# Will this change to a Trainium2 kernel pass its check?

The kernel runs 3 model parts in a row (sana, mpt1b, qwenmoe) on the 8 cores of one Trainium2 chip. It is written with Tile and Bass and kept as a source tree under src/, which a build step joins into one file. The check builds it, runs it in the instruction-level simulator with the race detector on, and compares the outputs with a reference. The source before the change passes.

## The change

~~~diff
--- a/src/common/section.py
+++ b/src/common/section.py
@@ -6,14 +6,12 @@
             self.used = (*self.used, name)
         return super().__getitem__(name)
 @contextmanager
-def section(k, name, apart=()):
+def section(k, name):
     end = k.sem("done." + name)
     k.buf.used = ()
     done = {(end, 1): []}
     with k.tc.tile_critical(name=name, done=done):
         yield
         k.nc.gpsimd.nop().then_inc(end, 1)
-        done[(end, 1)] += [k.buf[n][:] for n in k.buf.used if n not in apart]
-        for n in apart:
-            done[(k.sem("done." + n), 1)] = [k.buf[n][:]]
+        done[(end, 1)] += [k.buf[n][:] for n in k.buf.used]
 
--- a/src/mpt1b/attend.py
+++ b/src/mpt1b/attend.py
@@ -12,25 +12,27 @@
         nc.tensor.wait_ge(k.free[n % 4], n // 4)
         q, keys = b["m.qkT"][:, h, P * i : P * (i + 1)], b["m.qkT"][:, 2 + h, 0:width]
         nc.tensor.matmul(k.bank[n % 4][:, 0:width], q, keys, start=True, stop=True).then_inc(k.full[n % 4], 1)
+    if i == 0:
+        nc.vector.wait_ge(k.sem("alibi"), 3)
     for h in range(2):
         n, j = SCORE[i] + h, 2 * i + h
-        s, p = b["m.s"][:, h, 0:width], b["m.p"][:, h, 0:width]
-        top, total, inv = (b[x][:, j : j + 1] for x in ("m.max", "m.sum", "m.inv"))
-        if j == 0:
-            nc.vector.wait_ge(k.sem("alibi"), 3)
+        s, p, bias = b["m.s"][:, h, 0:width], b["m.p"][:, h, 0:width], b["m.alibi"][:, h, 384 - width : 384]
+        top, total = b["m.max"][:, j : j + 1], b["m.sum"][:, j : j + 1]
         nc.vector.wait_ge(k.full[n % 4], n // 4 + 1)
-        bias = b["m.alibi"][:, h, 384 - width : 384]
         nc.vector.scalar_tensor_tensor(s, k.bank[n % 4][:, 0:width], SCALE, bias, ALU.mult, ALU.add).then_inc(k.free[n % 4], 1)
         nc.vector.wait_ge(k.free[n % 4], n // 4 + 1)
         nc.vector.tensor_reduce(top, s, AX.X, ALU.max, negate=True).then_inc(v, 1)
-        nc.scalar.wait_ge(v, 3 * j + 1)
+        nc.scalar.wait_ge(v, 6 * i + h + 1)
         if i:
             m = PROBS + j - 2
             nc.scalar.wait_ge(k.full[4 + m % 3], m // 3 + 1)
         nc.scalar.activation(p, s, ACT.Exp, bias=top, accum_out=total).then_inc(a, 1)
+    for h in range(2):
+        j = 2 * i + h
+        p, inv = b["m.p"][:, h, 0:width], b["m.inv"][:, j : j + 1]
         nc.vector.wait_ge(a, j + 1)
-        nc.vector.reciprocal(inv, total).then_inc(v, 1)
-        nc.vector.wait_ge(v, 3 * j + 2)
+        nc.vector.reciprocal(inv, b["m.sum"][:, j : j + 1]).then_inc(v, 1)
+        nc.vector.wait_ge(v, 6 * i + 2 * h + 3)
         nc.vector.tensor_scalar(p, p, inv, None, ALU.mult).then_inc(v, 1)
 def mix(k, i):
     nc, b = k.nc, k.buf
@@ -39,7 +41,7 @@
         j = 2 * i + h
         m, n = PROBS + j, ATTEND[i] + h
         bank = k.bank[4 + m % 3][:].bitcast(BF)
-        nc.tensor.wait_ge(k.sem("soft_v"), 3 * j + 3)
+        nc.tensor.wait_ge(k.sem("soft_v"), 6 * i + 2 * h + 4)
         nc.tensor.wait_ge(k.free[4 + m % 3], m // 3)
         flip(nc, bank, [b["m.p"][:, h, P * r : P * (r + 1)] for r in range(i + 1)], b["ident"]).then_inc(k.full[4 + m % 3], 1)
         nc.scalar.wait_ge(k.full[4 + m % 3], m // 3 + 1)
--- a/src/mpt1b/config.py
+++ b/src/mpt1b/config.py
@@ -5,10 +5,10 @@
 HEAD = 128
 SCALE = 0.088388348
 MID = 1024
-QK, V, SCORE, ATTEND, OUT = (28, 30, 36), (29, 33, 39), (31, 37, 43), (34, 40, 45), (42, 47, 48)
-UP = ((49, 50), (55, 62), (68, 71))
-DOWN = ((51, 52, 53, 54), (63, 66, 67, 70), (72, 73, 75, 76))
-LN_IN, PROBS, F_MID, F_UP = 36, 45, (51, 52, 53), ((54, 55), (56, 59), (62, 63))
+QK, V, SCORE, ATTEND, OUT = (28, 30, 36), (29, 33, 39), (31, 37, 42), (34, 40, 45), (44, 47, 48)
+UP = ((49, 50), (55, 56), (69, 71))
+DOWN = ((51, 52, 53, 54), (61, 64, 65, 68), (72, 74, 75, 76))
+LN_IN, PROBS, F_MID, F_UP = 36, 45, (51, 52, 53), ((54, 55), (56, 58), (62, 63))
 TURN, REDUCE, SIDE_END = 2, 5, 8
 G_A, G_M = 42, 58
 
--- a/src/mpt1b/ln_in.py
+++ b/src/mpt1b/ln_in.py
@@ -9,6 +9,7 @@
     return k.buf[f"y0_{i + 1}"][:].rearrange("p r c -> p (r c)")[:, 0:DIM]
 def keep_residual(k, i):
     rows = k.buf[f"y0_{i + 1}"][:].rearrange("p r c -> p (r c)")
+    k.nc.sync.wait_ge(arrival(k, "y0", i + 1), 16)
     k.nc.sync.dma_start(out=k.buf["m.res"][:, i, :], in_=rows[:, bass.ds(k.core * COLS, COLS)]).then_inc(k.sem(f"m.res{i}"), 16)
 def measure(k, i):
     k.nc.vector.wait_ge(arrival(k, "y0", i + 1), 16)
@@ -20,8 +21,4 @@
     ln_rows.normalize(k, NORM, i, _rows(k, i), k.buf["m.z"][:, i % 2, :])
 def turn(k, i):
     ln_rows.turn(k, NORM, i, k.buf["m.z"][:, i % 2, :], k.buf["m.h"][:, i])
-def wait_read(k, engine):
-    engine.wait_ge(k.sem("mln_z"), 3)
-    for i in range(3):
-        engine.wait_ge(k.sem(f"m.res{i}"), 16)
 
--- a/src/mpt1b/plan.py
+++ b/src/mpt1b/plan.py
@@ -54,7 +54,7 @@
     return lambda slot: [(slot[:, :, :], source.rearrange("(c p) n -> p c n", p=P))]
 def loads(k):
     i, square, w = k.ins, (CHUNKS, COLS), k.ins["mpt1b_w_up"]
-    places = {"v": (10, None), "o": (11, None), "q": (0, sana.KV + 6), "k": (1, sana.KV + 7)}
+    places = {"v": (10, None), "q": (0, sana.KV + 6), "k": (1, sana.KV + 7), "o": (11, None)}
     first = [(f"m.w{n}", narrow(j), square, _chunks(i[f"mpt1b_w_{n}"][:, :]), after) for n, (j, after) in places.items()]
     free = (sana.QUERY + 3, sana.OUT + 3, sana.OUT + 3, sana.UP + 3)
     up = [(f"m.up{j}", narrow(2 + j), (4, MID), _chunks(w[512 * j : 512 * (j + 1), :]), free[j]) for j in range(4)]
--- a/src/qwenmoe/config.py
+++ b/src/qwenmoe/config.py
@@ -6,9 +6,9 @@
 PAST = 256
 SCALE = 0.088388348
 ROWS = 32
-SUM, QK, V, SCORE, MIX, OUT, ACC_END = 56, 60, 61, 64, 69, 74, 77
+SUM, QK, V, SCORE, MIX, OUT, ACC_END = 57, 62, 63, 66, 70, 73, 77
 KEYS = (20, 21, 24, 28, 29, 31, 34, 35)
-RMS, F_QUERY, F_PROBS, F_MIX, FLIP_END = 57, 58, 60, 61, 64
+RMS, F_QUERY, F_PROBS, F_MIX, FLIP_END = 57, 59, 60, 61, 64
 G_A = 60
 BIAS_PARTS, ANGLE_PARTS = 3, 2
 EPS = 1e-6
--- a/src/qwenmoe/plan.py
+++ b/src/qwenmoe/plan.py
@@ -1,7 +1,7 @@
 from src.common.kit import BF, F32, P
 from src.common.stream import TAIL, narrow
 from src.mpt1b import config as mpt
-from src.qwenmoe.config import CHUNKS, COLS, EXTRA, PAST, QK, ROWS, TOKENS, V
+from src.qwenmoe.config import CHUNKS, COLS, EXTRA, PAST, QK, ROWS, TOKENS
 CORE = ("core_a", "core_b", "hbm")
 SHARDS = {
     "qwenmoe_w_q": (None, CORE), "qwenmoe_w_k": (None, CORE), "qwenmoe_w_v": (None, CORE), "qwenmoe_w_o": (None, CORE),
@@ -57,9 +57,9 @@
 def loads(k):
     i, square = k.ins, (CHUNKS, COLS)
     keys = _cache_loads(k, "k", (narrow(8), narrow(9)), (None, None))
-    places = {"q": (("c", 0), None), "k": (("c", 8192), None), "v": (narrow(10), mpt.V[2])}
+    places = {"q": (narrow(10), mpt.V[2]), "k": (narrow(11), mpt.OUT[2]), "v": (("work", 0), mpt.ATTEND[2] + 1)}
     first = [(f"q.w{n}", at, square, _chunks(i[f"qwenmoe_w_{n}"][:, :]), after) for n, (at, after) in places.items()]
-    values = _cache_loads(k, "v", (("c", 0), ("c", 8192)), (QK, QK))
-    last = [("q.wo", narrow(10), square, _chunks(i["qwenmoe_w_o"][:, :]), V)]
+    values = _cache_loads(k, "v", (("c", 0), ("c", 8192)), (None, None))
+    last = [("q.wo", narrow(10), square, _chunks(i["qwenmoe_w_o"][:, :]), QK)]
     return keys, first, values + last
 
--- a/src/sana/down.py
+++ b/src/sana/down.py
@@ -12,8 +12,4 @@
     nc.vector.tensor_tensor(b["ys"][:, t, :], acc, b["x1"][:, t, :], op=ALU.add).then_inc(k.free[n % 4], 1)
     nc.gpsimd.wait_ge(k.free[n % 4], n // 4 + 1)
     gather_rows(k, b[f"y0_{t}"][:], b["ys"][:, t, :], arrival(k, "y0", t))
-def gathered(k):
-    for t in DOWN_ORDER:
-        k.nc.sync.wait_ge(arrival(k, "y0", t), 16)
-        k.nc.sync.nop().then_inc(k.sem(f"done.y0_{t}"), 1)
 
--- a/src/schedule.py
+++ b/src/schedule.py
@@ -33,29 +33,23 @@
         m_first, m_ups, m_downs = m_plan.loads(k)
         q_keys, q_first, q_last = q_plan.loads(k)
         stream.place_loads(k, [*first, *m_first, *q_keys, *m_ups, *m_downs, *q_first, *q_last])
-        tiles = [f"y0_{t}" for t in range(4)]
-        with section(k, "sana", apart=tiles):
-            sana_loads(k, [*first, *q_keys, *m_first])
+        with section(k, "rows"):
+            sana_loads(k, [*first, *q_keys[0:1], *m_first[0:3]])
             sana_attention(k)
             mix.wait_gathered(k, k.nc.sync)
-            stream.issue(k, m_ups[0:1])
+            stream.issue(k, [*q_keys[1:2], *m_first[3:4]])
             sana_mlp(k)
             up.wait_input(k, k.nc.sync)
-            stream.issue(k, m_ups[1:2])
-            down.gathered(k)
-        for t in (1, 2, 3, 0):
-            store_rows(k, 0, t, k.buf[tiles[t]])
-        with section(k, "mpt"):
+            stream.issue(k, m_ups[0:2])
             for i in range(3):
                 m_ln_in.keep_residual(k, i)
             stream.issue(k, [*m_ups[2:4], *m_downs[0:2]])
-            m_ln_in.wait_read(k, k.nc.sync)
-            stream.issue(k, q_first[0:2])
             mpt_attention(k)
             m_up.wait_input(k, k.nc.sync)
-            stream.issue(k, [*m_downs[2:4], *q_first[2:3]])
-        with section(k, "mlp"):
+            stream.issue(k, [*m_downs[2:4], *q_first])
             mpt_mlp(k)
+        for t in range(4):
+            store_rows(k, 0, t, k.buf[f"y0_{t}"])
         with section(k, "tokens"):
             qwen_scores(k, q_last)
         store_rows(k, 1, 0, k.buf["m.y1_0"])
@@ -131,33 +125,32 @@
     ln_mid.root(k, 0)
     out.step(k, 2)
     ln_mid.normalize(k, 0)
-    pe.warm(k, 10, 2)
+    pe.warm(k, 6, 2)
     ln_mid.turn(k, 0)
     ln_mid.root(k, 1)
+    ln_mid.normalize(k, 1)
     out.step(k, 3)
-    ln_mid.normalize(k, 1)
+    ln_mid.turn(k, 1)
+    keys.turn(k, 2)
+    ln_mid.root(k, 2)
+    ln_mid.normalize(k, 2)
     pe.warm(k, 10, 2)
-    ln_mid.turn(k, 1)
-    ln_mid.root(k, 2)
-    keys.turn(k, 2)
+    ln_mid.turn(k, 2)
     pe.warm(k, 8, 2)
     up.step(k, 0)
-    ln_mid.normalize(k, 2)
-    ln_mid.turn(k, 2)
     ln_mid.root(k, 3)
+    ln_mid.normalize(k, 3)
+    ln_mid.turn(k, 3)
     up.step(k, 1)
     up.turn(k, 0)
-    ln_mid.normalize(k, 3)
-    ln_mid.turn(k, 3)
     keys.turn(k, 3)
-    pe.warm(k, 10, 2)
-    keys.turn(k, 4)
     up.step(k, 2)
     up.turn(k, 1)
-    keys.turn(k, 5)
-    up.step(k, 3)
+    keys.turn(k, 4)
     up.turn(k, 2)
     pe.warm(k, 8, 2)
+    up.step(k, 3)
+    keys.turn(k, 5)
     up.turn(k, 3)
     acts.use(k, acts.LOG_EXP)
     pe.warm(k, 8, 2)
@@ -186,21 +179,23 @@
         qkv.turn(k, i)
         if i:
             attend.mix(k, i - 1)
+    attend.score(k, 2)
     m_out.step(k, 0)
     q_rows.send_residual(k)
-    attend.score(k, 2)
+    attend.mix(k, 2)
     m_ln_mid.root(k, 0)
-    attend.mix(k, 2)
+    m_ln_mid.normalize(k, 0)
     m_out.step(k, 1)
-    m_ln_mid.normalize(k, 0)
     m_ln_mid.turn(k, 0)
     m_ln_mid.root(k, 1)
+    m_ln_mid.normalize(k, 1)
     m_out.step(k, 2)
-    m_ln_mid.normalize(k, 1)
     m_ln_mid.turn(k, 1)
+    pe.warm(k, 12, 5)
     m_ln_mid.root(k, 2)
     m_ln_mid.normalize(k, 2)
     m_ln_mid.turn(k, 2)
+    pe.warm(k, 12, 5)
 def mpt_mlp(k):
     acts.use(k, acts.GELU)
     q_project.load(k)
@@ -213,27 +208,32 @@
     m_down.wait_parts(k, 0)
     q_rows.send_parts(k)
     m_up.step(k, 1, 0)
+    m_up.step(k, 1, 1)
     q_rows.add_up(k)
     q_rows.wait_parts(k)
     m_down.scatter(k, 0)
     q_rows.measure(k)
     m_up.turn(k, 1, 0)
     q_rows.turn(k)
+    m_up.turn(k, 1, 1)
+    m_down.step(k, 1, 0)
     q_project.project(k)
+    for t in range(4):
+        k.nc.gpsimd.wait_ge(exchange.arrival(k, "y0", t), 16)
 def qwen_scores(k, loads):
     stream.issue(k, loads)
-    m_up.step(k, 1, 1)
+    m_down.step(k, 1, 1)
     q_project.rotate(k)
     acts.use(k, acts.LOG_EXP)
     q_attend.turn(k)
-    m_up.turn(k, 1, 1)
-    m_down.step(k, 1, 0)
+    m_down.step(k, 1, 2)
     q_attend.score(k)
-    m_down.step(k, 1, 1)
-    q_attend.top(k)
-    m_down.step(k, 1, 2)
     m_down.reduce(k, 0)
     q_project.keep_residual(k)
+    q_attend.top(k)
+    m_down.step(k, 1, 3)
+    m_down.wait_parts(k, 1)
+    m_down.scatter(k, 1)
     q_attend.soften(k)
     acts.use(k, acts.GELU)
     m_up.step(k, 2, 0)
@@ -241,19 +241,15 @@
     k.nc.gpsimd.wait_ge(exchange.arrival(k, "y1", 0), 16)
 def qwen_mix(k):
     q_attend.mix(k)
-    m_down.step(k, 1, 3)
-    m_down.wait_parts(k, 1)
-    m_down.scatter(k, 1)
+    m_up.step(k, 2, 1)
     q_attend.send(k)
-    m_up.step(k, 2, 1)
     for g in range(2):
         m_up.turn(k, 2, g)
     m_down.step(k, 2, 0)
-    m_down.step(k, 2, 1)
     m_down.reduce(k, 1)
     q_out.step(k)
-    m_down.step(k, 2, 2)
-    m_down.step(k, 2, 3)
+    for c in range(1, 4):
+        m_down.step(k, 2, c)
     m_down.wait_parts(k, 2)
     m_down.scatter(k, 2)
     m_down.reduce(k, 2)
~~~

## Review

The diff rewrites the order of loads, sections and steps in src/schedule.py and removes waits such as m_ln_in.wait_read. Which section of that file issues each load on the sync queue?

~~~text
$ cat -n src/schedule.py | sed -n '1,80p'
1	from contextlib import ExitStack
2	from src.common import acts, consts, exchange, pe, stream
3	from src.common.arena import open_arena, place
4	from src.common.kit import Kit, P
5	from src.common.section import section
6	from src.mpt1b import alibi, attend, qkv
7	from src.mpt1b import config as mpt
8	from src.mpt1b import down as m_down
9	from src.mpt1b import ln_in as m_ln_in
10	from src.mpt1b import ln_mid as m_ln_mid
11	from src.mpt1b import out as m_out
12	from src.mpt1b import plan as m_plan
13	from src.mpt1b import up as m_up
14	from src.qwenmoe import attend as q_attend
15	from src.qwenmoe import keys
16	from src.qwenmoe import out as q_out
17	from src.qwenmoe import plan as q_plan
18	from src.qwenmoe import project as q_project
19	from src.qwenmoe import rows as q_rows
20	from src.sana import down, ln_in, ln_mid, mix, out, plan, project, state, up
21	SENDS = (1 + 4 * 8) + (3 * 5 + 1) + 4
22	def store_rows(k, out, t, name):
23	    k.nc.sync.dma_start(out=k.outs[out][t * P : (t + 1) * P, :], in_=name.rearrange("p r c -> p (r c)"))
24	def run(tc, ins, outs):
25	    with ExitStack() as stack:
26	        k = Kit(tc, ins, outs)
27	        open_arena(stack, k)
28	        consts.tables(k)
29	        alibi.table(k)
30	        for buffers in (consts.BUFFERS, plan.BUFFERS, m_plan.BUFFERS, m_plan.MLP_BUFFERS, q_plan.EARLY_BUFFERS, q_plan.BUFFERS):
31	            place(k, buffers)
32	        first = plan.loads(k)
33	        m_first, m_ups, m_downs = m_plan.loads(k)
34	        q_keys, q_first, q_last = q_plan.loads(k)
35	        stream.place_loads(k, [*first, *m_first, *q_keys, *m_ups, *m_downs, *q_first, *q_last])
36	        tiles = [f"y0_{t}" for t in range(4)]
37	        with section(k, "sana", apart=tiles):
38	            sana_loads(k, [*first, *q_keys, *m_first])
39	            sana_attention(k)
40	            mix.wait_gathered(k, k.nc.sync)
41	            stream.issue(k, m_ups[0:1])
42	            sana_mlp(k)
43	            up.wait_input(k, k.nc.sync)
44	            stream.issue(k, m_ups[1:2])
45	            down.gathered(k)
46	        for t in (1, 2, 3, 0):
47	            store_rows(k, 0, t, k.buf[tiles[t]])
48	        with section(k, "mpt"):
49	            for i in range(3):
50	                m_ln_in.keep_residual(k, i)
51	            stream.issue(k, [*m_ups[2:4], *m_downs[0:2]])
52	            m_ln_in.wait_read(k, k.nc.sync)
53	            stream.issue(k, q_first[0:2])
54	            mpt_attention(k)
55	            m_up.wait_input(k, k.nc.sync)
56	            stream.issue(k, [*m_downs[2:4], *q_first[2:3]])
57	        with section(k, "mlp"):
58	            mpt_mlp(k)
59	        with section(k, "tokens"):
60	            qwen_scores(k, q_last)
61	        store_rows(k, 1, 0, k.buf["m.y1_0"])
62	        with section(k, "decode"):
63	            qwen_mix(k)
64	        for i in (1, 2):
65	            store_rows(k, 1, i, k.buf[f"m.y1_{i}"])
66	        k.nc.sync.dma_start(out=outs[2][:, :], in_=k.buf["q.y2"][:].rearrange("t r c -> t (r c)"))
67	def sana_loads(k, loads):
68	    exchange.open_doors(k)
69	    plan.load_rests(k)
70	    ln_in.load(k, 0)
71	    ln_in.load(k, 1)
72	    k.core = k.nc.sync.partition_id()
73	    k.head0 = plan.first_column(k.nc.sync, k.core)
74	    stream.issue(k, loads[0:1])
75	    project.load_head_rows(k)
76	    stream.issue(k, loads[1:2])
77	    consts.load(k)
78	    for t in (2, 3):
79	        ln_in.load(k, t)
80	    stream.issue(k, loads[2:3])
~~~

The lines show every load of m_first issued in sana_loads and q_first split over lines 53 and 56, behind wait_read and m_up.wait_input. The diff moves q.wq, q.wk and q.wv in src/qwenmoe/plan.py. Which buffers lie in the places c and work there, and at which offsets?

~~~text
$ cat -n src/qwenmoe/plan.py | sed -n '1,66p'
1	from src.common.kit import BF, F32, P
2	from src.common.stream import TAIL, narrow
3	from src.mpt1b import config as mpt
4	from src.qwenmoe.config import CHUNKS, COLS, EXTRA, PAST, QK, ROWS, TOKENS, V
5	CORE = ("core_a", "core_b", "hbm")
6	SHARDS = {
7	    "qwenmoe_w_q": (None, CORE), "qwenmoe_w_k": (None, CORE), "qwenmoe_w_v": (None, CORE), "qwenmoe_w_o": (None, CORE),
8	    "qwenmoe_b_q": (CORE,), "qwenmoe_b_k": (CORE,), "qwenmoe_b_v": (CORE,),
9	    "qwenmoe_k_past": (None, CORE, None, None), "qwenmoe_v_past": (None, CORE, None, None),
10	}
11	EARLY_BUFFERS = {
12	    "q.xr": ("ring", TAIL, (TOKENS, 8, COLS), BF),
13	    "q.xs": ("ring", TAIL + 4096, (ROWS, COLS), BF),
14	}
15	BUFFERS = {
16	    "q.parts": ("b", 12288, (P, 2048), BF),
17	    "q.rows": ("work", 8192, (TOKENS, 2048), BF),
18	    "q.sq": ("ring", TAIL, (TOKENS, 2048), BF),
19	    "q.h": ("ring", TAIL + 4608, (P, CHUNKS, TOKENS), BF),
20	    "q.qk": ("keep", 1408, (TOKENS, 4, 2, 64), F32),
21	    "q.v": ("keep", 3456, (TOKENS, COLS), F32),
22	    "q.c": ("keep", 4832, (TOKENS, 4, 2, 64), F32),
23	    "q.s": ("work", 10240, (TOKENS, 4, 2, 64), F32),
24	    "q.rot": ("work", 8192, (TOKENS, 4, 2, 64), F32),
25	    "q.qb": ("keep", 11552, (TOKENS, COLS), BF),
26	    "q.qm": ("work", 22880, (P, 2, TOKENS, TOKENS), BF),
27	    "q.sc": ("a", 12288, (TOKENS, 2, EXTRA), F32),
28	    "q.p": ("a", 14368, (TOKENS, 2, EXTRA), F32),
29	    "q.pb": ("a", 16448, (TOKENS, 2, PAST), BF),
30	    "q.res": ("keep", 12064, (TOKENS, COLS), BF),
31	    "q.ss": ("keep", 12576, (TOKENS, 1), F32),
32	    "q.ms": ("keep", 12608, (TOKENS, 1), F32),
33	    "q.root": ("keep", 12640, (TOKENS, 1), F32),
34	    "q.top": ("keep", 12672, (TOKENS, 2), F32),
35	    "q.sum": ("keep", 12704, (TOKENS, 2), F32),
36	    "q.inv": ("keep", 12736, (TOKENS, 2), F32),
37	    "q.pn": ("keep", 12768, (TOKENS, 2), F32),
38	    "q.bias": ("b", 16384, (TOKENS, 3 * COLS), BF),
39	    "q.cos": ("b", 17920, (TOKENS, 64), BF),
40	    "q.sin": ("b", 18048, (TOKENS, 64), BF),
41	    "q.prod": ("keep", 15168, (TOKENS, 2, 128), F32),
42	    "q.pm": ("work", 0, (P, 4, TOKENS, TOKENS), BF),
43	    "q.mx": ("work", 2048, (TOKENS, COLS), BF),
44	    "q.mixO": ("work", 2560, (P, 32), BF),
45	    "q.ys": ("work", 3136, (TOKENS, COLS), BF),
46	    "q.y2": ("work", 3648, (TOKENS, 8, COLS), BF),
47	    "q.mixT": ("keep", 10144, (P, 8, 32), BF),
48	}
49	def _chunks(source):
50	    return lambda slot: [(slot[:, :, :], source.rearrange("(c p) n -> p c n", p=P))]
51	def _cache(source):
52	    return lambda slot: [(slot[:, :, :], source.rearrange("b h (p s) e -> p (b h) (s e)", p=P))]
53	def _cache_loads(k, which, places, after):
54	    past = k.ins[f"qwenmoe_{which}_past"]
55	    name = which.upper()
56	    return [(f"q.{name}{j}", places[j], (16, 256), _cache(past[8 * j : 8 * j + 8]), after[j]) for j in range(2)]
57	def loads(k):
58	    i, square = k.ins, (CHUNKS, COLS)
59	    keys = _cache_loads(k, "k", (narrow(8), narrow(9)), (None, None))
60	    places = {"q": (("c", 0), None), "k": (("c", 8192), None), "v": (narrow(10), mpt.V[2])}
61	    first = [(f"q.w{n}", at, square, _chunks(i[f"qwenmoe_w_{n}"][:, :]), after) for n, (at, after) in places.items()]
62	    values = _cache_loads(k, "v", (("c", 0), ("c", 8192)), (QK, QK))
63	    last = [("q.wo", narrow(10), square, _chunks(i["qwenmoe_w_o"][:, :]), V)]
64	    return keys, first, values + last
~~~

The neighbours of the moved loads matter too, since the diff also reorders the places of src/mpt1b/plan.py: which mpt1b buffers lie in the places c and work, at which offsets, and which release counts do m_ups and m_downs carry?

~~~text
$ cat -n src/mpt1b/plan.py | sed -n '1,72p'
1	from src.common.kit import BF, F32, P
2	from src.common.stream import narrow
3	from src.mpt1b.config import CHUNKS, COLS, DIM, MID, QK, TILES
4	from src.sana import config as sana
5	CORE = ("core_a", "core_b", "hbm")
6	SHARDS = {
7	    "mpt1b_w_q": (None, CORE), "mpt1b_w_k": (None, CORE), "mpt1b_w_v": (None, CORE), "mpt1b_w_o": (None, CORE),
8	    "mpt1b_g_m": (CORE,), "mpt1b_w_up": (None, CORE), "mpt1b_w_down": (CORE, None), "mpt1b_slope": (CORE,),
9	}
10	BUFFERS = {
11	    "m.h": ("a", 0, (P, TILES, CHUNKS, P), BF),
12	    "m.mixT": ("b", 4608, (P, TILES, CHUNKS, P), BF),
13	    "m.h2T": ("a", 0, (P, TILES, CHUNKS, P), BF),
14	    "m.res": ("keep", 4832, (P, TILES, COLS), BF),
15	    "m.x1": ("keep", 7072, (P, TILES, COLS), F32),
16	    "m.alibi": ("keep", 13120, (P, 2, 384), F32),
17	    "m.slope": ("keep", 16192, (P, 2), BF),
18	    "m.neg": ("keep", 17472, (P, 2), F32),
19	    "mmidst": ("keep", 16224, (P, TILES, 1, 6), F32),
20	    "mmidgot": ("keep", 16320, (P, TILES, 8, 6), F32),
21	    "mlnst": ("keep", 16896, (P, TILES, 4, 6), F32),
22	    "mlnmv": ("keep", 17184, (P, TILES, 2), F32),
23	    "mlntmp": ("keep", 17216, (P, TILES), F32),
24	    "mlnr": ("keep", 17248, (P, TILES), F32),
25	    "mmidmv": ("keep", 17280, (P, TILES, 2), F32),
26	    "mmidtmp": ("keep", 17312, (P, TILES), F32),
27	    "mmidr": ("keep", 17344, (P, TILES), F32),
28	    "m.max": ("keep", 17376, (P, 6), F32),
29	    "m.sum": ("keep", 17408, (P, 6), F32),
30	    "m.inv": ("keep", 17440, (P, 6), F32),
31	    "m.qkT": ("work", 0, (P, 4, TILES * P), BF),
32	    "m.v": ("work", 3072, (P, TILES, COLS), BF),
33	    "m.s": ("work", 4608, (P, 2, 384), F32),
34	    "m.p": ("work", 7680, (P, 2, 384), BF),
35	    "m.pT": ("work", 9216, (P, 2, 384), BF),
36	    "m.mixO": ("work", 10976, (P, TILES, COLS), BF),
37	    "m.zs": ("work", 14048, (P, 2, COLS), BF),
38	    "m.h2O": ("work", 15200, (P, TILES, COLS), BF),
39	    "m.z": ("work", 24736, (P, 2, DIM), BF),
40	    "m.gap": ("work", 24736, (P, 2, 384), F32),
41	    "m.qk": ("work", 32928, (P, 2, 512), BF),
42	}
43	MLP_BUFFERS = {
44	    "m.part": ("b", 0, (P, TILES, DIM), BF),
45	    "m.got": ("work", 24736, (P, 2, 8, COLS), BF),
46	    "m.y1_0": ("a", 0, (P, 8, COLS), BF),
47	    "m.y1_1": ("a", 4096, (P, 8, COLS), BF),
48	    "m.ys": ("work", 12512, (P, TILES, COLS), BF),
49	    "m.hid": ("work", 32928, (P, 2, 512), BF),
50	    "m.hidT": ("work", 16736, (P, TILES, 8, P), BF),
51	    "m.y1_2": ("a", 8192, (P, 8, COLS), BF),
52	}
53	def _chunks(source):
54	    return lambda slot: [(slot[:, :, :], source.rearrange("(c p) n -> p c n", p=P))]
55	def loads(k):
56	    i, square, w = k.ins, (CHUNKS, COLS), k.ins["mpt1b_w_up"]
57	    places = {"v": (10, None), "o": (11, None), "q": (0, sana.KV + 6), "k": (1, sana.KV + 7)}
58	    first = [(f"m.w{n}", narrow(j), square, _chunks(i[f"mpt1b_w_{n}"][:, :]), after) for n, (j, after) in places.items()]
59	    free = (sana.QUERY + 3, sana.OUT + 3, sana.OUT + 3, sana.UP + 3)
60	    up = [(f"m.up{j}", narrow(2 + j), (4, MID), _chunks(w[512 * j : 512 * (j + 1), :]), free[j]) for j in range(4)]
61	    w = i["mpt1b_w_down"]
62	    free = (sana.DOWN + 3, sana.DOWN + 3, QK[2], QK[2])
63	    down = [(f"m.down{j}", narrow((6, 7, 0, 1)[j]), (2, DIM), _chunks(w[COLS * j : COLS * (j + 1), :]), free[j]) for j in range(4)]
64	    return first, up, down
~~~

q.wv now lies at work 0, under m.qkT, m.v, m.s and the first bytes of m.p, and q.V0 and q.V1 lie at c 0 and c 8192 without a release count. How does the stream turn a release count into a wait, and where do narrow slots lie?

~~~text
$ cat -n src/common/stream.py | sed -n '1,60p'
1	from src.common.arena import start_of
2	from src.common.kit import BF, P
3	WIDE, NARROW = 10_368, 8_192
4	TAIL = 12 * NARROW
5	def wide(j):
6	    return ("ring", WIDE * j)
7	def narrow(j):
8	    return ("ring", NARROW * j)
9	def place_loads(k, loads):
10	    for name, (region, offset), shape, _, _ in loads:
11	        k.buf[name] = k.nc.alloc_sbuf_tensor_at(name, [P, *shape], BF, offset=start_of(region) + offset)
12	def filled(k, name):
13	    return k.sem(f"filled.{name}")
14	def issue(k, loads):
15	    sp = k.nc.sync
16	    for name, _, _, parts, after in loads:
17	        if after is not None:
18	            sp.wait_ge(k.full[after % 4], after // 4 + 1)
19	        for slot_part, source in parts(k.buf[name]):
20	            sp.dma_start(out=slot_part, in_=source).then_inc(filled(k, name), 16)
~~~

The same two moves need the earlier tenants: which sana buffers lie in c and in work 0 to 8192, since q.V0 and q.V1 lose their counts in the diff?

~~~text
$ cat -n src/sana/plan.py | sed -n '8,86p'
8	    "sana_w_mup": (None, CORE), "sana_b_mup": (CORE,), "sana_w_mdown": (None, CORE), "sana_b_mdown": (CORE,),
9	}
10	BUFFERS = {
11	    "x": ("c", 0, (P, TILES, DIM), BF),
12	    "h": ("a", 0, (P, TILES, CHUNKS, P), BF),
13	    "mixT": ("b", 0, (P, TILES, CHUNKS, P), BF),
14	    "h2T": ("a", 0, (P, TILES, CHUNKS, P), BF),
15	    "hidT": ("b", 0, (P, TILES, CHUNKS, P), BF),
16	    **{f"y0_{t}": ("c", 4480 * t, (P, 8, COLS), BF) for t in range(TILES)},
17	    "brow": ("keep", 1408, (1, BROW), BF),
18	    "xres": ("keep", 4832, (P, TILES, COLS), BF),
19	    "x1": ("keep", 7072, (P, TILES, COLS), F32),
20	    "lnst": ("keep", 11552, (P, TILES, 5, 6), F32),
21	    "lnmv": ("keep", 12032, (P, TILES, 2), F32),
22	    "lntmp": ("keep", 12064, (P, TILES), F32),
23	    "lnr": ("keep", 12096, (P, TILES), F32),
24	    "midst": ("keep", 12128, (P, TILES, 1, 6), F32),
25	    "midgot": ("keep", 12224, (P, TILES, 8, 6), F32),
26	    "midmv": ("keep", 12992, (P, TILES, 2), F32),
27	    "midtmp": ("keep", 13024, (P, TILES), F32),
28	    "midr": ("keep", 13056, (P, TILES), F32),
29	    "kt": ("work", 0, (P, TILES, HEAD_COLS), BF),
30	    "vt": ("work", 2304, (P, TILES, HEAD_COLS), BF),
31	    "qs": ("work", 4608, (P, 2, HEAD_COLS), BF),
32	    "qT": ("work", 5760, (P, 3, TILES * P), BF),
33	    "saug": ("work", 8832, (P, 3, 132), BF),
34	    "den": ("work", 9632, (P, 2, 3, 4), F32),
35	    "rec": ("work", 9728, (P, 2, 3, 4), F32),
36	    "ms": ("work", 9824, (P, 2, HEAD_COLS), BF),
37	    "mixO": ("work", 10976, (P, TILES, 256), BF),
38	    "mixR": ("work", 13024, (32, TILES, P), BF),
39	    "zs": ("work", 14048, (P, 2, HEAD_COLS), BF),
40	    "h2O": ("work", 15200, (P, TILES, 256), BF),
41	    "h2R": ("work", 17248, (32, TILES, P), BF),
42	    "hs": ("work", 18272, (P, 2, HEAD_COLS), BF),
43	    "hidO": ("work", 19424, (P, TILES, 256), BF),
44	    "hidR": ("work", 21472, (32, TILES, P), BF),
45	    "ys": ("work", 22496, (P, TILES, COLS), BF),
46	}
47	def first_column(engine, core):
48	    first = core * HEAD_COLS - ((core + 1) >> 3) * REPEATED
49	    return engine.snap(first.with_bounds(min_val=0, max_val=DIM - HEAD_COLS))
50	def _heads(k, source):
51	    def parts(slot):
52	        cols = bass.ds(k.head0, HEAD_COLS)
53	        rows = source[0:2176, cols].rearrange("(k p) c -> p k c", p=P)
54	        return [(slot[:, 0:17, :], rows), (slot[0:64, 17, :], source[2176:DIM, cols])]
55	    return parts
56	def _by_core(source, rows):
57	    n = DIM // rows
58	    per = source[0 : rows * n].rearrange("(r f) c -> r f c", f=rows)
59	    def parts(slot):
60	        out = [(slot[:, g : 2 * n : 2, :], per[:, P * g : P * (g + 1), :].rearrange("r p c -> p r c")) for g in range(2)]
61	        if n == 7:
62	            first = 7 * rows - REPEATED
63	            out.append((slot[REPEATED:P, 14, :], source[first + REPEATED : first + P, :]))
64	            out.append((slot[:, 15, :], source[first + P : first + 256, :]))
65	        return out
66	    return parts
67	def _rests(source, rows):
68	    def parts(slot):
69	        first = [rows * r + 256 for r in range(7)] + [DIM - 32 if rows == HEAD_COLS else 0]
70	        out = [(slot[16 * r : 16 * r + 16, 16:18, :], source[f : f + 32, :].rearrange("(h p) c -> p h c", h=2)) for r, f in enumerate(first) if f]
71	        if rows == COLS:
72	            out += [(slot[112:128, 16, :], source[2216:2232, :]), (slot[112:120, 17, :], source[2232:2240, :])]
73	        return out
74	    return parts
75	def load_rests(k):
76	    for name, rows in (("wo", HEAD_COLS), ("wup", COLS), ("wdown", COLS)):
77	        source = k.ins["sana_w_o" if name == "wo" else "sana_w_m" + name[1:]]
78	        for out, in_ in _rests(source, rows)(k.buf["sana." + name]):
79	            k.nc.gpsimd.dma_start(out=out, in_=in_).then_inc(k.sem(f"rest.sana.{name}"), 16)
80	def loads(k):
81	    i = k.ins
82	    heads, cols = (CHUNKS, HEAD_COLS), (CHUNKS, COLS)
83	    return [
84	        ("sana.wk", wide(0), heads, _heads(k, i["sana_w_k"]), None),
85	        ("sana.wv", wide(1), heads, _heads(k, i["sana_w_v"]), None),
86	        ("sana.wq", wide(2), heads, _heads(k, i["sana_w_q"]), None),
~~~

In those lines release counts become waits on k.full, and y0_0 to y0_3 lie in c under q.V0 and q.V1; ys lies at work 22496, below q.qm at 22880. The diff waits on exchange.arrival for y0. Open hazards: V loads over y0, m.mixT over hidT in b, turn counts out of order. What does one arrival prove?

~~~text
$ cat -n src/common/exchange.py | sed -n '1,60p'
1	from src.common.kit import CORES
2	GROUP = [list(range(CORES))]
3	ARRIVED = 16
4	def arrival(k, what, t):
5	    return k.sem(f"got.{what}{t}")
6	def open_doors(k):
7	    k.nc.gpsimd.remote_sem_update_broadcast(k.sem("door"), k.sem("sent"), bir_kernel_barrier=GROUP)
8	def _send(k, dst, src, sem, **pattern):
9	    return k.nc.gpsimd.remote_dma_broadcast_einops(dst, src, remote_sem=sem, local_sem=k.sem("sent"), **pattern)
10	def gather_rows(k, dst, src, sem):
11	    _send(k, dst, src, sem, repeat="R p f -> S p R f")
12	def gather_rest(k, dst, src, sem):
13	    _send(k, dst, src, sem, repeat="R (h p) f -> S (R p) h f", sizes=dict(h=2))
14	def gather_tokens(k, dst, src, sem):
15	    _send(k, dst, src, sem, repeat="R p f -> S (R p) f")
16	def scatter_columns(k, dst, src, sem):
17	    _send(k, dst, src, sem, rearrange="R p (S f) -> S p R f")
18	def return_credit(k, name):
19	    k.nc.gpsimd.remote_sem_update_broadcast(k.sem(name), k.sem("sent"))
~~~

One arrival also has other waiters. Which lines of src wait on an arrival, gather rows or scatter, since peers write m.mixT in region b at 4608, over the sana hidT of a slower core?

~~~text
$ grep -rnE 'arrival\(|gather_rows\(|gather\(|DOWN_ORDER|wait_read|def gather|open_doors' src
src/mpt1b/down.py:31:    scatter_columns(k, k.buf["m.got"][:, i % 2], k.buf["m.part"][:, i, :], arrival(k, "mpart", i))
src/mpt1b/down.py:35:    nc.tensor.wait_ge(arrival(k, "mpart", i), 16)
src/mpt1b/down.py:41:    gather_rows(k, b[f"m.y1_{i}"][:], b["m.ys"][:, i, :], arrival(k, "y1", i))
src/mpt1b/ln_mid.py:14:    gather_rows(k, b["m.h2T"][:, i].rearrange("p (r g) f -> p r (g f)", g=2), b["m.h2O"][:, i, :], arrival(k, "mh2", i))
src/mpt1b/ln_in.py:14:    k.nc.vector.wait_ge(arrival(k, "y0", i + 1), 16)
src/mpt1b/ln_in.py:23:def wait_read(k, engine):
src/mpt1b/up.py:9:        nc.tensor.wait_ge(arrival(k, "mh2", i), 16)
src/mpt1b/up.py:22:    engine.wait_ge(arrival(k, "mh2", 0), 16)
src/mpt1b/attend.py:61:    gather_rows(k, k.buf["m.mixT"][:, i].rearrange("p (r g) f -> p r (g f)", g=2), b["m.mixO"][:, i, :], arrival(k, "mmix", i))
src/mpt1b/out.py:11:    nc.tensor.wait_ge(arrival(k, "mmix", i), 16)
src/qwenmoe/rows.py:10:    gather_rows(k, b["q.xr"][:], b["q.xs"][1:ROWS:2, :], arrival(k, "qx", 0))
src/qwenmoe/rows.py:12:    gather_tokens(k, k.buf["q.parts"][:], k.buf["m.part"][1:ROWS:2, 0, :], arrival(k, "qpart", 0))
src/qwenmoe/rows.py:14:    k.nc.gpsimd.wait_ge(arrival(k, "qpart", 0), 16)
src/qwenmoe/rows.py:17:    nc.tensor.wait_ge(arrival(k, "qx", 0), 16)
src/qwenmoe/rows.py:18:    nc.tensor.wait_ge(arrival(k, "qpart", 0), 16)
src/qwenmoe/attend.py:93:    gather_rows(k, b["q.mixT"][:], b["q.mixO"][:], arrival(k, "qmix", 0))
src/qwenmoe/out.py:9:    nc.tensor.wait_ge(arrival(k, "qmix", 0), 16)
src/qwenmoe/out.py:18:    gather_rows(k, b["q.y2"][:], b["q.ys"][:], arrival(k, "y2", 0))
src/sana/down.py:3:from src.sana.config import B_DOWN, DOWN, DOWN_ORDER
src/sana/down.py:8:    n, t = DOWN + i, DOWN_ORDER[i]
src/sana/down.py:9:    nc.tensor.wait_ge(arrival(k, "hid", t), 32)
src/sana/down.py:14:    gather_rows(k, b[f"y0_{t}"][:], b["ys"][:, t, :], arrival(k, "y0", t))
src/sana/down.py:15:def gathered(k):
src/sana/down.py:16:    for t in DOWN_ORDER:
src/sana/down.py:17:        k.nc.sync.wait_ge(arrival(k, "y0", t), 16)
src/sana/mix.py:42:        engine.wait_ge(arrival(k, "mix", t), 32)
src/sana/config.py:9:DOWN_ORDER = (1, 2, 3, 0)
src/sana/state.py:6:def gather(k):
src/sana/up.py:12:    nc.tensor.wait_ge(arrival(k, "h2", t), 32)
src/sana/up.py:31:        engine.wait_ge(arrival(k, "h2", t), 32)
src/sana/out.py:14:    nc.tensor.wait_ge(arrival(k, "mix", t), 32)
src/schedule.py:52:            m_ln_in.wait_read(k, k.nc.sync)
src/schedule.py:68:    exchange.open_doors(k)
src/schedule.py:107:    state.gather(k)
src/schedule.py:241:    k.nc.gpsimd.wait_ge(exchange.arrival(k, "y1", 0), 16)
src/schedule.py:261:        k.nc.gpsimd.wait_ge(exchange.arrival(k, "y1", i), 16)
src/schedule.py:262:    k.nc.gpsimd.wait_ge(exchange.arrival(k, "y2", 0), 16)
src/common/exchange.py:4:def arrival(k, what, t):
src/common/exchange.py:6:def open_doors(k):
src/common/exchange.py:10:def gather_rows(k, dst, src, sem):
(46 lines in all)
~~~

Removing the section boundary between sana and mpt leaves order to semaphores, per the diff of src/schedule.py. In which order do the sana steps stand, and which loads slices are issued there?

~~~text
$ cat -n src/schedule.py | sed -n '80,159p'
80	    stream.issue(k, loads[2:3])
81	    out.load(k)
82	    stream.issue(k, loads[3:])
83	    project.load_column_rows(k)
84	    alibi.load(k)
85	def sana_attention(k):
86	    acts.use(k, acts.LOG_EXP)
87	    state.clear(k)
88	    ln_mid.clear(k)
89	    up.clear(k)
90	    ln_in.measure(k, 0)
91	    consts.cast_tables(k)
92	    ln_in.normalize(k, 0)
93	    ln_in.measure(k, 1)
94	    consts.turn_vectors(k)
95	    ln_in.turn(k, 0)
96	    pe.warm(k, 28, 1)
97	    for t in range(4):
98	        project.keys(k, t)
99	        if t < 3:
100	            ln_in.normalize(k, t + 1)
101	            ln_in.turn(k, t + 1)
102	        if t < 2:
103	            ln_in.measure(k, t + 2)
104	        project.values(k, t)
105	    k.nc.gpsimd.wait_ge(k.sem("door"), 16)
106	    project.query(k, 0)
107	    state.gather(k)
108	    project.query(k, 1)
109	    project.turn_query(k, 0)
110	    mix.attend(k, 0)
111	    project.query(k, 2)
112	    mix.turn(k, 0)
113	    project.turn_query(k, 1)
114	    mix.attend(k, 1)
115	    project.query(k, 3)
116	    mix.turn(k, 1)
117	    project.turn_query(k, 2)
118	    mix.attend(k, 2)
119	    project.turn_query(k, 3)
120	    mix.turn(k, 2)
121	    mix.attend(k, 3)
122	    mix.turn(k, 3)
123	    alibi.make(k)
124	def sana_mlp(k):
125	    acts.use(k, acts.GELU)
126	    keys.turn(k, 0)
127	    keys.turn(k, 1)
128	    pe.warm(k, 10, 2)
129	    out.step(k, 0)
130	    out.step(k, 1)
131	    ln_mid.root(k, 0)
132	    out.step(k, 2)
133	    ln_mid.normalize(k, 0)
134	    pe.warm(k, 10, 2)
135	    ln_mid.turn(k, 0)
136	    ln_mid.root(k, 1)
137	    out.step(k, 3)
138	    ln_mid.normalize(k, 1)
139	    pe.warm(k, 10, 2)
140	    ln_mid.turn(k, 1)
141	    ln_mid.root(k, 2)
142	    keys.turn(k, 2)
143	    pe.warm(k, 8, 2)
144	    up.step(k, 0)
145	    ln_mid.normalize(k, 2)
146	    ln_mid.turn(k, 2)
147	    ln_mid.root(k, 3)
148	    up.step(k, 1)
149	    up.turn(k, 0)
150	    ln_mid.normalize(k, 3)
151	    ln_mid.turn(k, 3)
152	    keys.turn(k, 3)
153	    pe.warm(k, 10, 2)
154	    keys.turn(k, 4)
155	    up.step(k, 2)
156	    up.turn(k, 1)
157	    keys.turn(k, 5)
158	    up.step(k, 3)
159	    up.turn(k, 2)
~~~

Lines 4-19 of exchange.py and the grep show one arrival counter per tile; m.mixT tile 0 starts where hidT tile 1 does (4608), so y0_1 guards it. New hazard: q.pm at work 0 and q.mx at 2048 now share bytes with q.wv. When does src/qwenmoe/attend.py write q.pm and q.qm, and behind which waits?

~~~text
$ cat -n src/qwenmoe/attend.py | sed -n '1,80p'
1	from src.common.exchange import arrival, gather_rows
2	from src.common.kit import ACT, ALU, AX, BF, P
3	from src.common.pe import chain, flip
4	from src.common.stream import filled
5	from src.qwenmoe.config import COLS, F_MIX, F_PROBS, F_QUERY, HEAD, KEYS, MIX, PAST, SCALE, SCORE, TOKENS, V
6	def turn(k):
7	    nc, b, m = k.nc, k.buf, F_QUERY
8	    bank = k.bank[4 + m % 3][:].bitcast(BF)
9	    nc.tensor.wait_ge(k.sem("rot_v"), 5)
10	    nc.tensor.wait_ge(k.free[4 + m % 3], m // 3)
11	    blocks = [b["q.qb"][:, HEAD * h : HEAD * (h + 1)] for h in range(2)]
12	    flip(nc, bank, blocks, b["ident"], pitch=TOKENS).then_inc(k.full[4 + m % 3], 1)
13	    nc.vector.wait_ge(k.full[4 + m % 3], m // 3 + 1)
14	    queries = bank[:, 0:32].rearrange("p (h b) -> p h b", h=2).unsqueeze(3).to_broadcast([P, 2, TOKENS, TOKENS])
15	    own = b["delta"][:].unsqueeze(1).to_broadcast([P, 2, TOKENS, TOKENS])
16	    nc.vector.tensor_tensor(b["q.qm"][:], queries, own, op=ALU.mult).then_inc(k.free[4 + m % 3], 1)
17	def score(k):
18	    nc, b, v, m = k.nc, k.buf, k.sem("att_v"), F_QUERY
19	    nc.tensor.wait_ge(k.free[4 + m % 3], m // 3 + 1)
20	    for m in KEYS[5:]:
21	        nc.tensor.wait_ge(k.free[4 + m % 3], m // 3 + 1)
22	    for h in range(2):
23	        n = SCORE + h
24	        nc.tensor.wait_ge(k.free[n % 4], n // 4)
25	        pairs = [(b["q.qm"][:, h, s, :], b[f"q.K{s // 8}"][:, 2 * (s % 8) + h, :]) for s in range(TOKENS)]
26	        chain(nc, k.bank[n % 4][0:TOKENS, 0:PAST], pairs).then_inc(k.full[n % 4], 1)
27	    rot = b["q.rot"][:].rearrange("t g s e -> t g (s e)")
28	    for h in range(2):
29	        new = b["q.sc"][:, h, PAST : PAST + 1]
30	        nc.vector.tensor_tensor_reduce(b["q.prod"][:, h], rot[:, h], rot[:, 2 + h], SCALE, 0.0, ALU.mult, ALU.add, new).then_inc(v, 1)
31	def top(k):
32	    nc, b, v = k.nc, k.buf, k.sem("att_v")
33	    for h in range(2):
34	        n = SCORE + h
35	        nc.vector.wait_ge(k.full[n % 4], n // 4 + 1)
36	        nc.vector.tensor_scalar(b["q.sc"][:, h, 0:PAST], k.bank[n % 4][0:TOKENS, 0:PAST], SCALE, None, ALU.mult).then_inc(k.free[n % 4], 1)
37	    nc.vector.wait_ge(v, 2)
38	    for n in (SCORE, SCORE + 1):
39	        nc.vector.wait_ge(k.free[n % 4], n // 4 + 1)
40	    nc.vector.tensor_reduce(b["q.top"][:], b["q.sc"][:, :, 0 : PAST + 1], AX.X, ALU.max, negate=True).then_inc(v, 1)
41	def soften(k):
42	    nc, b, v, a = k.nc, k.buf, k.sem("att_v"), k.sem("att_a")
43	    nc.scalar.wait_ge(v, 3)
44	    for h in range(2):
45	        p, s = b["q.p"][:, h, 0 : PAST + 1], b["q.sc"][:, h, 0 : PAST + 1]
46	        nc.scalar.activation(p, s, ACT.Exp, bias=b["q.top"][:, h : h + 1], accum_out=b["q.sum"][:, h : h + 1]).then_inc(a, 1)
47	    nc.vector.wait_ge(a, 2)
48	    nc.vector.reciprocal(b["q.inv"][:], b["q.sum"][:]).then_inc(v, 1)
49	    nc.vector.wait_ge(v, 4)
50	    nc.vector.tensor_tensor(b["q.pn"][:], b["q.p"][:, :, PAST], b["q.inv"][:], op=ALU.mult).then_inc(v, 1)
51	    for h in range(2):
52	        nc.vector.tensor_scalar(b["q.pb"][:, h, :], b["q.p"][:, h, 0:PAST], b["q.inv"][:, h : h + 1], None, ALU.mult).then_inc(v, 1)
53	def turn_probs(k):
54	    nc, b, m = k.nc, k.buf, F_PROBS
55	    bank = k.bank[4 + m % 3][:].bitcast(BF)
56	    nc.tensor.wait_ge(k.sem("att_v"), 7)
57	    nc.tensor.wait_ge(k.free[4 + m % 3], m // 3)
58	    blocks = [b["q.pb"][:, h, P * s : P * (s + 1)] for h in range(2) for s in range(2)]
59	    flip(nc, bank, blocks, b["ident"], pitch=TOKENS).then_inc(k.full[4 + m % 3], 1)
60	    nc.vector.wait_ge(k.full[4 + m % 3], m // 3 + 1)
61	    probs = bank[:, 0:64].rearrange("p (g b) -> p g b", g=4).unsqueeze(3).to_broadcast([P, 4, TOKENS, TOKENS])
62	    own = b["delta"][:].unsqueeze(1).to_broadcast([P, 4, TOKENS, TOKENS])
63	    nc.vector.tensor_tensor(b["q.pm"][:], probs, own, op=ALU.mult).then_inc(k.free[4 + m % 3], 1)
64	def mix(k):
65	    nc, b, m, n = k.nc, k.buf, F_PROBS, MIX
66	    nc.tensor.wait_ge(k.free[4 + m % 3], m // 3 + 1)
67	    for j in range(2):
68	        nc.tensor.wait_ge(filled(k, f"q.V{j}"), 16)
69	    nc.tensor.wait_ge(k.free[n % 4], n // 4)
70	    for h in range(2):
71	        pairs = [
72	            (b["q.pm"][:, 2 * h + s, t, :], b[f"q.V{t // 8}"][:, 2 * (t % 8) + h, P * s : P * (s + 1)])
73	            for t in range(TOKENS)
74	            for s in range(2)
75	        ]
76	        last = chain(nc, k.bank[n % 4][0:TOKENS, HEAD * h : HEAD * (h + 1)], pairs)
77	    last.then_inc(k.full[n % 4], 1)
78	    nc.vector.wait_ge(k.free[V % 4], V // 4 + 1)
79	    nc.vector.wait_ge(k.full[n % 4], n // 4 + 1)
80	    for h in range(2):
~~~

The other side of that overlap is the reader of q.wv, and q_project.load now starts without the section boundary that stood before it, into q.bias at b 16384 over m.mixT. What does project.py wait for, and which count does the last read of q.wv carry?

~~~text
$ cat -n src/qwenmoe/project.py | sed -n '1,78p'
1	from src.common.arena import SIDE
2	from src.common.kit import ALU
3	from src.common.pe import chain
4	from src.common.stream import filled
5	from src.mpt1b.config import REDUCE
6	from src.qwenmoe.config import ANGLE_PARTS, BIAS_PARTS, CHUNKS, COLS, QK, RMS, ROWS, TOKENS, V
7	def load(k):
8	    nc, b, i = k.nc, k.buf, k.ins
9	    for j, name in enumerate("qkv"):
10	        source = i[f"qwenmoe_b_{name}"][:].unsqueeze(0).to_broadcast([TOKENS, COLS])
11	        nc.scalar.dma_start(out=b["q.bias"][:, COLS * j : COLS * (j + 1)], in_=source).then_inc(k.sem("q.bias"), 16)
12	    for name in ("cos", "sin"):
13	        source = i["qwenmoe_" + name][:, :].to_broadcast([TOKENS, 64])
14	        nc.scalar.dma_start(out=b["q." + name][:], in_=source).then_inc(k.sem("q.angles"), 16)
15	def keep_residual(k):
16	    k.nc.sync.wait_ge(k.free[SIDE], REDUCE + 1)
17	    k.nc.sync.dma_start(out=k.buf["q.res"][:], in_=k.buf["m.ys"][1:ROWS:2, 0, :]).then_inc(k.sem("q.res"), 16)
18	def project(k):
19	    nc, b = k.nc, k.buf
20	    nc.tensor.wait_ge(k.free[4 + RMS % 3], RMS // 3 + 1)
21	    for n, names in ((QK, "qk"), (V, "v")):
22	        nc.tensor.wait_ge(k.free[n % 4], n // 4)
23	        for g, name in enumerate(names):
24	            nc.tensor.wait_ge(filled(k, "q.w" + name), 16)
25	            pairs = [(b["q.h"][:, c, :], b["q.w" + name][:, c, :]) for c in range(CHUNKS)]
26	            last = chain(nc, k.bank[n % 4][0:TOKENS, COLS * g : COLS * (g + 1)], pairs)
27	        last.then_inc(k.full[n % 4], 1)
28	    nc.vector.wait_ge(k.sem("q.bias"), 16 * BIAS_PARTS)
29	    nc.vector.wait_ge(k.sem("rms_p"), 1)
30	    for n, out, first in ((QK, b["q.qk"][:].rearrange("t g s e -> t (g s e)"), 0), (V, b["q.v"][:], 2 * COLS)):
31	        width = out.shape[1]
32	        nc.vector.wait_ge(k.full[n % 4], n // 4 + 1)
33	        bias = b["q.bias"][:, first : first + width]
34	        nc.vector.scalar_tensor_tensor(out, k.bank[n % 4][0:TOKENS, 0:width], b["q.root"][:], bias, ALU.mult, ALU.add).then_inc(k.free[n % 4], 1)
35	def rotate(k):
36	    nc, b, v = k.nc, k.buf, k.sem("rot_v")
37	    eight = lambda x: b[x][:].rearrange("t g s e -> t (g s) e")
38	    nc.vector.wait_ge(k.sem("q.angles"), 16 * ANGLE_PARTS)
39	    nc.vector.wait_ge(k.free[QK % 4], QK // 4 + 1)
40	    for out, angle in (("q.c", "q.cos"), ("q.s", "q.sin")):
41	        nc.vector.tensor_tensor(eight(out), eight("q.qk"), b[angle][:].unsqueeze(1).to_broadcast([TOKENS, 8, 64]), op=ALU.mult).then_inc(v, 1)
42	    nc.vector.wait_ge(v, 2)
43	    c, s, rot = b["q.c"], b["q.s"], b["q.rot"]
44	    nc.vector.tensor_tensor(rot[:, :, 0, :], c[:, :, 0, :], s[:, :, 1, :], op=ALU.subtract).then_inc(v, 1)
45	    nc.vector.tensor_tensor(rot[:, :, 1, :], c[:, :, 1, :], s[:, :, 0, :], op=ALU.add).then_inc(v, 1)
46	    nc.vector.wait_ge(v, 4)
47	    nc.vector.tensor_copy(b["q.qb"][:], rot[:, 0:2].rearrange("t g s e -> t (g s e)")).then_inc(v, 1)
~~~

The diff moves keys.turn among the ln_mid and up turns of sana without a hunk for src/sana/config.py. Which flip counts do those steps carry?

~~~text
$ grep -rnE '\bF_[A-Z]+|\bKEYS\b|\bQUERY, |OUT, UP|\bDOWN\b.*=|\bG_[A-Z]\b|\bLN_MID\b|\bPROBS\b|SUM\b|\bRMS\b' src
src/mpt1b/down.py:6:from src.mpt1b.config import COLS, DOWN, F_UP, REDUCE
src/mpt1b/down.py:15:        m = F_UP[i][g]
src/mpt1b/ln_mid.py:3:from src.mpt1b.config import COLS, F_MID, G_M
src/mpt1b/ln_mid.py:4:NORM = ln_cols.ColumnNorm("mmid", COLS, F_MID, (128, 128), G_M, None)
src/mpt1b/config.py:10:DOWN = ((51, 52, 53, 54), (63, 66, 67, 70), (72, 73, 75, 76))
src/mpt1b/config.py:11:LN_IN, PROBS, F_MID, F_UP = 36, 45, (51, 52, 53), ((54, 55), (56, 59), (62, 63))
src/mpt1b/config.py:13:G_A, G_M = 42, 58
src/mpt1b/ln_in.py:4:from src.mpt1b.config import COLS, DIM, G_A, LN_IN
src/mpt1b/ln_in.py:7:NORM = ln_rows.RowNorm("mln", 512, 0, LN_IN, (FIRST, OTHER, OTHER), DIM, G_A, None)
src/mpt1b/up.py:5:from src.mpt1b.config import CHUNKS, F_UP, UP
src/mpt1b/up.py:17:        m = F_UP[i - 1][g]
src/mpt1b/up.py:24:    nc, b, n, m = k.nc, k.buf, UP[i][g], F_UP[i][g]
src/mpt1b/attend.py:5:from src.mpt1b.config import ATTEND, HEAD, PROBS, SCALE, SCORE, TURN
src/mpt1b/attend.py:28:            m = PROBS + j - 2
src/mpt1b/attend.py:40:        m, n = PROBS + j, ATTEND[i] + h
src/mpt1b/attend.py:51:        m, n = PROBS + 2 * i + h, ATTEND[i] + h
src/qwenmoe/config.py:9:SUM, QK, V, SCORE, MIX, OUT, ACC_END = 56, 60, 61, 64, 69, 74, 77
src/qwenmoe/config.py:10:KEYS = (20, 21, 24, 28, 29, 31, 34, 35)
src/qwenmoe/config.py:11:RMS, F_QUERY, F_PROBS, F_MIX, FLIP_END = 57, 58, 60, 61, 64
src/qwenmoe/config.py:12:G_A = 60
src/qwenmoe/project.py:6:from src.qwenmoe.config import ANGLE_PARTS, BIAS_PARTS, CHUNKS, COLS, QK, RMS, ROWS, TOKENS, V
src/qwenmoe/project.py:20:    nc.tensor.wait_ge(k.free[4 + RMS % 3], RMS // 3 + 1)
src/qwenmoe/rows.py:5:from src.qwenmoe.config import CHUNKS, DIM, EPS, G_A, RMS, ROWS, SUM, TOKENS
src/qwenmoe/rows.py:21:        n, cols = SUM + c, slice(512 * c, 512 * (c + 1))
src/qwenmoe/rows.py:31:    for n in range(SUM, SUM + 4):
src/qwenmoe/rows.py:39:    nc, b, m = k.nc, k.buf, RMS
src/qwenmoe/rows.py:41:    for n in range(SUM, SUM + 4):
src/qwenmoe/rows.py:47:    gain = b["cols"][:, G_A : G_A + CHUNKS].unsqueeze(2).to_broadcast([P, CHUNKS, TOKENS])
src/qwenmoe/attend.py:5:from src.qwenmoe.config import COLS, F_MIX, F_PROBS, F_QUERY, HEAD, KEYS, MIX, PAST, SCALE, SCORE, TOKENS, V
src/qwenmoe/attend.py:7:    nc, b, m = k.nc, k.buf, F_QUERY
src/qwenmoe/attend.py:18:    nc, b, v, m = k.nc, k.buf, k.sem("att_v"), F_QUERY
src/qwenmoe/attend.py:20:    for m in KEYS[5:]:
src/qwenmoe/attend.py:54:    nc, b, m = k.nc, k.buf, F_PROBS
src/qwenmoe/attend.py:65:    nc, b, m, n = k.nc, k.buf, F_PROBS, MIX
src/qwenmoe/attend.py:85:    nc, b, m, n = k.nc, k.buf, F_MIX, MIX
src/qwenmoe/keys.py:4:from src.qwenmoe.config import KEYS
src/qwenmoe/keys.py:7:    m, slot = KEYS[g], f"q.K{g // 4}"
src/sana/mix.py:5:from src.sana.config import F_MIX, F_QUERY, GROUPS, MIX, STATE
src/sana/mix.py:8:    n, m = MIX + t, F_QUERY[t]
src/sana/mix.py:25:        m = F_MIX[t - 2]
(54 lines in all)
~~~

Project.py lines 24-27 finish q.wv at V on tensor; q.pm follows from F_PROBS, later, so that overlap is closed. The flip grep was cut before src/sana/config.py: open. q.bias over m.mixT stays open. Weightiest: q.V0 follows the y0 stores on sync without a count. What do docs say on order of critical sections and DMAs of one queue?

~~~text
$ grep -rnE 'tile_critical|[Cc]ritical|FIFO|same queue|one queue|same ring|in order|program order' docs
(library or docs, not printed)
~~~

The docs grep did not show whether one queue or a section entry orders the y0 stores before q.V0; that stays open, as do the flip counts of src/sana/config.py and q.bias over m.mixT. The printed lines give a heavier hazard: q.qm at work 22880 lies over ys tile 0 (22496 to 23056), and removing down.gathered takes away what showed peers had received it. Does the check report this?

## Verdict

1. The change merges sana, mpt and mlp into one section, removes down.gathered, moves the Qwen weights and renumbers steps.
2. ys starts at work 22496 and each tile takes 560 bytes, so tile 0 ends at 23056. q.qm starts at 22880 and shares 176 bytes with it. DOWN_ORDER sends tile 0 last; gather_rows reads ys for every peer.
3. Before, each core's sync queue waited for y0_0 in down.gathered ahead of the residual copies and later weights. A peer's later mpart or qpart message therefore showed that y0_0 had reached it.
4. Now sync waits for y0_1 to y0_3 in keep_residual, and y0_0 is awaited on gpsimd at the end of rows, after mpart and qpart are sent. That wait shows what a core received, not that its own sends have finished reading ys. No message sent after a peer's wait is awaited before q_attend.turn writes q.qm; y1_0 comes later. The write races with the send's read.
5. Closed: q.wv waits for count 46, after the m.p flips and m.v reads; q.pm is written after V. m.mixT tile 0 starts at b 4608, beyond hidT tile 0. The softmax counts 6i+h+1, 6i+2h+3 and 6i+2h+4 match the increments.
6. Open: q.V0 and q.V1 over the y0 stores, q.bias over m.mixT, and the sana flip counts; each is likely ordered. Step 4 weighs most.

Forecast: data race.

## The check

~~~text
tile_stack_sana_mpt1b_qwenmoe.py: 42 modules, 1628 lines
E   concourse.bass_interp.WorkerRaceCondition: Worker process crashed during simulation: 1 (exit code 1), 2 (exit code 1), 3 (exit code 1), 4 (exit code 1), 5 (exit code 1), 6 (exit code 1), 7 (exit code 1), 8 (exit code 1)
E   Worker 1 raised bass_rust.RaceCondition: Single-core race (core 0)
E   WRITE(timed_kernel/q.qm_192) without proper synchronization with prior op READ(timed_kernel/ys_140) that updates sent to 528, but this WRITE only waited on sent >= 0. The prior op reads the source of core 0's remote-DMA group 32: 8 of 8 directions arrived; core 0 semaphore 174: arrival value 6, this WRITE is ordered after 16; core 4 semaphore 174: arrival value 10, this WRITE is ordered after 0; core 3 semaphore 174: arrival value 10, this WRITE is ordered after 0; core 6 semaphore 174: arrival value 10, this WRITE is ordered after 0; core 5 semaphore 174: arrival value 10, this WRITE is ordered after 0; core 2 semaphore 174: arrival value 10, this WRITE is ordered after 0; core 1 semaphore 174: arrival value 12, this WRITE is ordered after 0; core 7 semaphore 174: arrival value 12, this WRITE is ordered after 0 (semaphore values counted in increments since the start of the program).
E   Prior Instruction I-1665 :  PL RemoteDMABroadcastHostgenTriggerAnt wait:S[free3]>=7 out=[dt.bfloat16@timed_kernel/y0_0_108_set:[[2240, 128], [1, 2240]]] in=[dt.bfloat16@timed_kernel/ys_140_set:[[1120, 128], [1, 280]]] contiguous_bytes=560 remote_sem=174 remote_sem_name=got.y00 local_sem_update=SyncUpdate(sync_type='semaphore', id=119, ant_name='sent', update_mode='sem-add-imm', update_value=16, update_reg=None) src_stride_d=0 src_stride_i=262144 src_stride_j=0 dst_stride_s=560 dst_stride_i=262144 dst_stride_j=0 dim_i=128 dim_j=1 dst_shared=False cce=0 cce_dtype=0 replica_group_size=8 port_peer_only=False  layer=timed_kernel
E   Current Instruction I-2787 : DVE TensorTensor wait:S[full6]>=20 out=[dt.bfloat16@timed_kernel/q.qm_192_set:[[512, 128], [1, 512]]] in=[dt.bfloat16@bank6_set:[[1024, 128], [1, 32], [0, 16]], dt.bfloat16@timed_kernel/delta_100_set:[[256, 128], [0, 2], [1, 256]]] op=AluOpType.mult  update:S[free6]++1 layer=timed_kernel
E   Prior READ AP: PhysicalAccessPattern(ap=[[1120, 128], [1, 280]], offset=0, dtype=dt.bfloat16, dynamic_ap_info=None, memref='timed_kernel/ys_140', memsetref='timed_kernel/ys_140_set', shape_register=None, bass_ap=None)
E   Current WRITE AP: PhysicalAccessPattern(ap=[[512, 128], [1, 512]], offset=0, dtype=dt.bfloat16, dynamic_ap_info=None, memref='timed_kernel/q.qm_192', memsetref='timed_kernel/q.qm_192_set', shape_register=None, bass_ap=None)
E   Shadow view of prior READ:1068
E   Shadow view of current WRITE:1644
E   Prior Instruction Traceback:
E     File "test_sim_stack_sana_mpt1b_qwenmoe.py", line 1161, in test_tile_stack_sana_mpt1b_qwenmoe
E       _rtest()
E     File "test_sim_stack_sana_mpt1b_qwenmoe.py", line 867, in test_tile_stack_sana_mpt1b_qwenmoe
E       _ret = tile_stack_sana_mpt1b_qwenmoe_kernel(tc, ins, outs)
E     File "src/main.py:8, in tile_stack_sana_mpt1b_qwenmoe_kernel
E       schedule__run(tc, ins, outs)
E     File "src/schedule.py:41, in schedule__run
E       schedule__sana_mlp(k)
E     File "src/schedule.py:162, in schedule__sana_mlp
E       sana_down__step(k, i)
E     File "src/sana/down.py:14, in sana_down__step
E       common_exchange__gather_rows(k, b[f"y0_{t}"][:], b["ys"][:, t, :], common_exchange__arrival(k, "y0", t))
E     File "src/common/exchange.py:11, in common_exchange__gather_rows
E       common_exchange___send(k, dst, src, sem, repeat="R p f -> S p R f")
E     File "src/common/exchange.py:9, in common_exchange___send
E       return k.nc.gpsimd.remote_dma_broadcast_einops(dst, src, remote_sem=sem, local_sem=k.sem("sent"), **pattern)
E     File "concourse/bass.py", line 830, in remote_dma_broadcast_einops
E   Current Instruction Traceback:
E     File "test_sim_stack_sana_mpt1b_qwenmoe.py", line 1161, in test_tile_stack_sana_mpt1b_qwenmoe
E       _rtest()
E     File "test_sim_stack_sana_mpt1b_qwenmoe.py", line 867, in test_tile_stack_sana_mpt1b_qwenmoe
E       _ret = tile_stack_sana_mpt1b_qwenmoe_kernel(tc, ins, outs)
E     File "src/main.py:8, in tile_stack_sana_mpt1b_qwenmoe_kernel
E       schedule__run(tc, ins, outs)
E     File "src/schedule.py:54, in schedule__run
E       schedule__qwen_scores(k, q_last)
E     File "src/schedule.py:228, in schedule__qwen_scores
E       qwenmoe_attend__turn(k)
E     File "src/qwenmoe/attend.py:16, in qwenmoe_attend__turn
E       nc.vector.tensor_tensor(b["q.qm"][:], queries, own, op=common_kit__ALU.mult).then_inc(k.free[4 + m % 3], 1)
E   caused by RuntimeError: in instruction I-2787: OpDebugInfo(OpDebugInfoData { op_name: None, tensorizer_id: None, filename: Some("tile_stack_sana_mpt1b_qwenmoe.py"), lineno: Some(882), bass_funcname: Some("qwenmoe_attend__turn"), kernel_name: Some("test_tile_stack_sana_mpt1b_qwenmoe:timed_kernel"), 
E   (The other workers' errors are in this exception's `raised`, and on stderr.)
1 failed
~~~

## Finding the cause

The result answers yes: the write of q.qm is not ordered after peers received y0_0 from core 0's ys. To place a wait whose effect peers see: in which order do the sends and the y0 waits stand in mpt_mlp and qwen_scores of the changed file?

~~~text
$ cat -n src/schedule.py | sed -n '160,239p'
160	    keys.turn(k, 7)
161	    for i in range(1, 4):
162	        down.step(k, i)
163	def mpt_attention(k):
164	    m_ln_in.measure(k, 0)
165	    m_ln_in.normalize(k, 0)
166	    pe.warm(k, 24, 2)
167	    m_ln_in.turn(k, 0)
168	    pe.warm(k, 20, 2)
169	    for i in range(3):
170	        qkv.keys(k, i)
171	        if i < 2:
172	            m_ln_in.measure(k, i + 1)
173	            m_ln_in.normalize(k, i + 1)
174	        if i:
175	            attend.score(k, i - 1)
176	        if i < 2:
177	            m_ln_in.turn(k, i + 1)
178	        qkv.values(k, i)
179	        qkv.turn(k, i)
180	        if i:
181	            attend.mix(k, i - 1)
182	    attend.score(k, 2)
183	    m_out.step(k, 0)
184	    q_rows.send_residual(k)
185	    attend.mix(k, 2)
186	    m_ln_mid.root(k, 0)
187	    m_ln_mid.normalize(k, 0)
188	    m_out.step(k, 1)
189	    m_ln_mid.turn(k, 0)
190	    m_ln_mid.root(k, 1)
191	    m_ln_mid.normalize(k, 1)
192	    m_out.step(k, 2)
193	    m_ln_mid.turn(k, 1)
194	    pe.warm(k, 12, 5)
195	    m_ln_mid.root(k, 2)
196	    m_ln_mid.normalize(k, 2)
197	    m_ln_mid.turn(k, 2)
198	    pe.warm(k, 12, 5)
199	def mpt_mlp(k):
200	    acts.use(k, acts.GELU)
201	    q_project.load(k)
202	    for g in range(2):
203	        m_up.step(k, 0, g)
204	    for g in range(2):
205	        m_up.turn(k, 0, g)
206	    for c in range(4):
207	        m_down.step(k, 0, c)
208	    m_down.wait_parts(k, 0)
209	    q_rows.send_parts(k)
210	    m_up.step(k, 1, 0)
211	    m_up.step(k, 1, 1)
212	    q_rows.add_up(k)
213	    q_rows.wait_parts(k)
214	    m_down.scatter(k, 0)
215	    q_rows.measure(k)
216	    m_up.turn(k, 1, 0)
217	    q_rows.turn(k)
218	    m_up.turn(k, 1, 1)
219	    m_down.step(k, 1, 0)
220	    q_project.project(k)
221	    for t in range(4):
222	        k.nc.gpsimd.wait_ge(exchange.arrival(k, "y0", t), 16)
223	def qwen_scores(k, loads):
224	    stream.issue(k, loads)
225	    m_down.step(k, 1, 1)
226	    q_project.rotate(k)
227	    acts.use(k, acts.LOG_EXP)
228	    q_attend.turn(k)
229	    m_down.step(k, 1, 2)
230	    q_attend.score(k)
231	    m_down.reduce(k, 0)
232	    q_project.keep_residual(k)
233	    q_attend.top(k)
234	    m_down.step(k, 1, 3)
235	    m_down.wait_parts(k, 1)
236	    m_down.scatter(k, 1)
237	    q_attend.soften(k)
238	    acts.use(k, acts.GELU)
239	    m_up.step(k, 2, 0)
~~~

The race message asks for a chain from each peer's receipt of y0_0 to the q.qm write. Which engine sends the qpart message, and which instruction waits for it ahead of the Qwen projection?

~~~text
$ cat -n src/qwenmoe/rows.py | sed -n '1,52p'
1	from src.common.exchange import arrival, gather_rows, gather_tokens
2	from src.common.kit import ACT, ALU, BF, P
3	from src.common.norm import inverse_root_on_pool
4	from src.common.pe import flip
5	from src.qwenmoe.config import CHUNKS, DIM, EPS, G_A, RMS, ROWS, SUM, TOKENS
6	def send_residual(k):
7	    nc, b = k.nc, k.buf
8	    nc.vector.tensor_copy(b["q.xs"][:], b["m.x1"][0:ROWS, 0, :]).then_inc(k.sem("q.xs"), 1)
9	    nc.gpsimd.wait_ge(k.sem("q.xs"), 1)
10	    gather_rows(k, b["q.xr"][:], b["q.xs"][1:ROWS:2, :], arrival(k, "qx", 0))
11	def send_parts(k):
12	    gather_tokens(k, k.buf["q.parts"][:], k.buf["m.part"][1:ROWS:2, 0, :], arrival(k, "qpart", 0))
13	def wait_parts(k):
14	    k.nc.gpsimd.wait_ge(arrival(k, "qpart", 0), 16)
15	def add_up(k):
16	    nc, b = k.nc, k.buf
17	    nc.tensor.wait_ge(arrival(k, "qx", 0), 16)
18	    nc.tensor.wait_ge(arrival(k, "qpart", 0), 16)
19	    residual = b["q.xr"][:].rearrange("t r c -> t (r c)")
20	    for c in range(4):
21	        n, cols = SUM + c, slice(512 * c, 512 * (c + 1))
22	        acc = k.bank[n % 4][0:TOKENS, :]
23	        nc.tensor.wait_ge(k.free[n % 4], n // 4)
24	        nc.tensor.matmul(acc, b["pick"][:], b["q.parts"][:, cols], start=True, stop=False)
25	        nc.tensor.matmul(acc, b["ident"][0:TOKENS, 0:TOKENS], residual[:, cols], start=False, stop=True).then_inc(k.full[n % 4], 1)
26	        engine, copy = (nc.scalar, nc.scalar.copy) if c % 2 else (nc.vector, nc.vector.tensor_copy)
27	        engine.wait_ge(k.full[n % 4], n // 4 + 1)
28	        copy(b["q.rows"][:, cols], acc).then_inc(k.free[n % 4], 1)
29	def measure(k):
30	    nc, b = k.nc, k.buf
31	    for n in range(SUM, SUM + 4):
32	        nc.scalar.wait_ge(k.free[n % 4], n // 4 + 1)
33	    nc.scalar.activation(b["q.sq"][:], b["q.rows"][:], ACT.Square, accum_out=b["q.ss"][:]).then_inc(k.sem("rms_a"), 1)
34	    nc.vector.wait_ge(k.sem("rms_a"), 1)
35	    nc.vector.tensor_scalar(b["q.ms"][:], b["q.ss"][:], 1.0 / DIM, EPS, ALU.mult, ALU.add).then_inc(k.sem("rms_v"), 1)
36	    nc.gpsimd.wait_ge(k.sem("rms_v"), 1)
37	    inverse_root_on_pool(k, b["q.root"][:], b["q.ms"][:]).then_inc(k.sem("rms_p"), 1)
38	def turn(k):
39	    nc, b, m = k.nc, k.buf, RMS
40	    bank = k.bank[4 + m % 3][:].bitcast(BF)
41	    for n in range(SUM, SUM + 4):
42	        nc.tensor.wait_ge(k.free[n % 4], n // 4 + 1)
43	    nc.tensor.wait_ge(k.free[4 + m % 3], m // 3)
44	    blocks = [b["q.rows"][:, P * c : P * (c + 1)] for c in range(CHUNKS)]
45	    flip(nc, bank, blocks, b["ident"], pitch=TOKENS).then_inc(k.full[4 + m % 3], 1)
46	    nc.vector.wait_ge(k.full[4 + m % 3], m // 3 + 1)
47	    gain = b["cols"][:, G_A : G_A + CHUNKS].unsqueeze(2).to_broadcast([P, CHUNKS, TOKENS])
48	    turned = bank[:, 0 : CHUNKS * TOKENS].rearrange("p (c t) -> p c t", c=CHUNKS)
49	    nc.vector.tensor_tensor(b["q.h"][:], turned, gain, op=ALU.mult).then_inc(k.free[4 + m % 3], 1)
~~~

The message names one pair, q.qm after ys. Other workers' reports may name further pairs that a patch must also cure. Which pairs of WRITE or READ does the whole check.log hold?

~~~text
$ grep -rnE 'without proper synchronization' check.log
559:E   WRITE(timed_kernel/q.qm_192) without proper synchronization with prior op READ(timed_kernel/ys_140) that updates sent to 528, but this WRITE only waited on sent >= 0. The prior op reads the source of core 0's remote-DMA group 32: 8 of 8 directions arrived; core 0 semaphore 174: arrival value 6, this WRITE is or
~~~

The y0 waits stand at lines 221 and 222, behind send_parts (209) and scatter (214); gpsimd sends qpart and tensor waits for it at rows.py line 18; every matching line of check.log names q.qm after ys. Does moving the y0 waits ahead of send_parts cure that pair?

The race detector names the vector write of q.qm (attend.py line 16) against the gpsimd send of y0_0 from ys (down.py line 14). They share work bytes 22880 to 23056. In the message core 0 is ordered after its own arrival, but after 0 increments of got.y00 on cores 1 to 7. Removing down.gathered took the y0_0 wait from sync, and its replacement at schedule.py lines 221 and 222 comes behind send_parts and scatter. The qpart message that each peer sends, and that tensor awaits at rows.py line 18 before the matmuls leading to q.qm, therefore says nothing about y0_0 at that peer. With the y0 waits ahead of send_parts on gpsimd, each qpart arrival carries that order to the writer.

~~~diff
--- a/src/schedule.py
+++ b/src/schedule.py
@@ -206,6 +206,8 @@
     for c in range(4):
         m_down.step(k, 0, c)
     m_down.wait_parts(k, 0)
+    for t in range(4):
+        k.nc.gpsimd.wait_ge(exchange.arrival(k, "y0", t), 16)
     q_rows.send_parts(k)
     m_up.step(k, 1, 0)
     m_up.step(k, 1, 1)
@@ -218,8 +220,6 @@
     m_up.turn(k, 1, 1)
     m_down.step(k, 1, 0)
     q_project.project(k)
-    for t in range(4):
-        k.nc.gpsimd.wait_ge(exchange.arrival(k, "y0", t), 16)
 def qwen_scores(k, loads):
     stream.issue(k, loads)
     m_down.step(k, 1, 1)
~~~

The race of q.qm with ys should disappear, because each peer sends qpart only after y0_0 has reached it, and the check should pass. One remaining doubt is q.V0 and q.V1, which are loaded over the y0 tiles straight after their stores; they are likely ordered.

~~~text
tile_stack_sana_mpt1b_qwenmoe.py: 42 modules, 1628 lines
Relative error of output 0 in the simulator: 2.831e-03
Relative error of output 1 in the simulator: 4.248e-03
Relative error of output 2 in the simulator: 5.190e-03
1 passed
~~~

The fix was run again with one part left out at a time (lines of the changed kernel):
- src/schedule.py:209: needed; without it: E   concourse.bass_interp.WorkerRaceCondition: Worker process crashed during simulation: 1 (exit code 1), 2 (exit code 1), 3 (exit code 1), 4 (exit code 1), 5 (exit code 1), 6 (exit code 1), 7 (exit c
- src/schedule.py:221: not needed, the check passes without it.

What is left of the fix, which passes:

~~~diff
--- a/src/schedule.py
+++ b/src/schedule.py
@@ -206,6 +206,8 @@
     for c in range(4):
         m_down.step(k, 0, c)
     m_down.wait_parts(k, 0)
+    for t in range(4):
+        k.nc.gpsimd.wait_ge(exchange.arrival(k, "y0", t), 16)
     q_rows.send_parts(k)
     m_up.step(k, 1, 0)
     m_up.step(k, 1, 1)
~~~

## Why

The change drops down.gathered, whose sync-queue waits covered y0_0, and puts gpsimd waits on the y0 arrivals at the end of mpt_mlp in src/schedule.py, behind send_parts and scatter. q.qm (work 22880) overlaps tile 0 of ys (22496 to 23056), the source of the y0_0 send. In the failing run, the race detector reported core 0's q.qm write as ordered after 16 of its own got.y00, but after 0 on cores 1 to 7. With the four y0 waits ahead of send_parts, the check passed, with or without those at the end. The runs do not isolate the y0_0 wait from the other three. In this kernel, reuse of ys bytes held where each peer's y0_0 wait came before a message that the writer awaited, and failed where it came after those messages.

Read before the verdict: src/schedule.py:1-80, src/qwenmoe/plan.py:1-66, src/mpt1b/plan.py:1-72, src/common/stream.py:1-60, src/sana/plan.py:8-86, src/common/exchange.py:1-60, src/schedule.py:80-159, src/qwenmoe/attend.py:1-80, src/qwenmoe/project.py:1-78.
